# Will this change to a Trainium2 kernel pass its check?

The kernel runs 3 model parts in a row (pe, gru, lumina) on the 8 cores of one Trainium2 chip. It is written with Tile and Bass and kept as a source tree under src/, which a build step joins into one file. The check builds it, runs it in the instruction-level simulator with the race detector on, and compares the outputs with a reference. The source before the change passes.

## The change

~~~diff
--- a/src/common/consts.py
+++ b/src/common/consts.py
@@ -2,10 +2,7 @@
 import ml_dtypes
 from src.common.names import ALU, BF, F32, P
 ROWS = (
-    ("k_ident", 0, (P, P), BF, "start", "end"),
-    ("k_turn", 256, (P, P), BF, "start", "end"),
-    ("k_head", 512, (P, P), BF, "start", "end"),
-    ("k_ones", 768, (P, P), BF, "start", "end"),
+    ("k_mats", 0, (P, 4, P), BF, "start", "end"),
     ("k_minus", 1024, (P, P), F32, "start", "end"),
     ("k_neghalf", 3200, (P, 1), F32, "start", "end"),
     ("k_eps", 3232, (P, 4), F32, "start", "end"),
@@ -17,12 +14,13 @@
         turn[i + 1, i], turn[i, i + 1] = -1.0, 1.0
     head[:64, :64] = head[64:, 64:] = 1.0 / 64
     return np.concatenate([ident, turn, head, np.ones((P, P))], axis=1).astype(ml_dtypes.bfloat16)
+def name_matrices(sb):
+    sb.k_ident, sb.k_turn, sb.k_head, sb.k_ones = (sb.k_mats[:, i] for i in range(4))
 def load(k, batch):
     nc, sb = k.nc, k.sb
     packed = nc.inline_tensor(tables(), name="const_tables")
     minus = nc.inline_tensor((-np.eye(P)).astype(np.float32), name="const_minus")
-    for i, t in enumerate((sb.k_ident, sb.k_turn, sb.k_head, sb.k_ones)):
-        batch.load(nc.scalar, t[:, :], packed[:, i * P : (i + 1) * P])
+    batch.load(nc.scalar, sb.k_mats[:, :, :].rearrange("p a b -> p (a b)"), packed[:, :])
     batch.load(nc.scalar, sb.k_minus[:, :], minus[:, :])
     nc.gpsimd.memset(sb.k_neghalf[:, :], -0.5)
     for i, eps in enumerate(EPS_COLS):
--- a/src/common/norm.py
+++ b/src/common/norm.py
@@ -10,7 +10,8 @@
     k.act.after(k.pe, mark)
     m = k.act.mark(nc.scalar.activation(out=ln, in_=k.sb.bank(bank)[:, 0:n], func=ACT.Ln, scale=1.0 / width, bias=eps))
     k.act.after(k.act, m)
-    return k.act.mark(nc.scalar.activation(out=rstd, in_=ln, func=ACT.Exp, scale=-0.5))
+    m = k.act.mark(nc.scalar.activation(out=rstd, in_=ln, func=ACT.Exp, scale=-0.5))
+    return m
 def feature_norm(k, x, x_mark, parts, c, sq, ln, rstd, chunks, n, width, eps, banks, out, gain, bias, free=None):
     nc, sb = k.nc, k.sb
     total = sums(k, parts, banks[0], n)
--- a/src/common/rope.py
+++ b/src/common/rope.py
@@ -22,14 +22,15 @@
     cos = sin = done = turned = None
 def rotate(k, raw, raw_mark, n, cos, sin, bank, bank_free, t1, t2, before, outs, adder):
     nc, sb, r = k.nc, k.sb, Turn()
+    r.adder = adder
     ps = sb.bank(bank)[:, 0:n]
     for line in (k.pe, k.pool):
         line.after(*raw_mark)
     k.pe.after(*bank_free)
     r.turned = k.pe.mark(nc.tensor.matmul(ps, lhsT=sb.k_turn[:, :], rhs=raw, start=True, stop=True))
     if before:
-        k.pool.after(adder, before.done)
-        k.dve.after(adder, before.done)
+        k.pool.after(before.adder, before.done)
+        k.dve.after(before.adder, before.done)
     r.cos = k.pool.mark(nc.gpsimd.tensor_mul(t1, raw, cos))
     k.dve.after(k.pe, r.turned)
     r.sin = k.dve.mark(nc.vector.tensor_mul(t2, ps, sin))
--- a/src/common/vectors.py
+++ b/src/common/vectors.py
@@ -1,30 +1,29 @@
 from src.common.names import ALU, BF, F32, P
-EARLY = (("pe_g_a", 8), ("pe_b_a", 8), ("pe_b_q", 1), ("pe_b_k", 1))
-LATE = (
+LIST = (
     ("pe_b_o", 8), ("pe_ls_a", 8), ("pe_g_m", 8), ("pe_b_m", 8), ("pe_b_down", 8), ("pe_ls_m", 8), ("pe_b_up", 32),
     ("lumina_b_mod", 9), ("lumina_cond", 12),
 )
 HEADS = (("lumina_gq", "lumina_g_qn", "lumina_g_qn"), ("lumina_gk", "lumina_g_kn", "lumina_g_kn"), ("lumina_gqk", "lumina_g_qn", "lumina_g_kn"))
 COL, _n = {}, 0
-for _name, _rows in (*EARLY, *LATE):
+for _name, _rows in LIST:
     COL[_name] = (_n, _rows)
     _n += _rows
 for _name, _a, _b in HEADS:
     COL[_name] = (_n, 1)
     _n += 1
-N_EARLY, N_ALL = sum(n for _, n in EARLY), _n
+N_ALL = _n
 ROWS = (
-    ("v_early", 1536, (32, P), BF, "start", "qkv"),
-    ("v_late", 1792, (P, P), BF, "start", "att"),
+    ("v_rows", 1792, (P, P), BF, "start", "att"),
     ("v_cols", 2048, (P, P), F32, "start", "end"),
     ("v_bols", 2560, (P, 8), F32, "start", "end"),
     ("v_bdls", 2592, (P, 8), F32, "start", "end"),
     ("v_ba", 2624, (P, 8), BF, "start", "end"),
+    ("v_ga", 1536, (P, 8), BF, "start", "end"),
+    ("v_gaf", 1568, (P, 8), F32, "start", "end"),
     ("v_cqk", 2656, (P, 2), F32, "start", "end"),
-    ("v_bv", 2688, (1, P), BF, "start", "end"),
-    ("v_st", 2976, (P, 3, 2, 6), F32, "start", "end"),
-    ("v_mv", 3136, (P, 3, 2), F32, "start", "end"),
-    ("v_rs", 3168, (P, 3), F32, "start", "end"),
+    ("v_st", 1600, (P, 3, 2, 6), F32, "start", "end"),
+    ("v_mv", 1760, (P, 3, 2), F32, "start", "end"),
+    ("v_rs", 3840, (P, 3), F32, "start", "end"),
 )
 def col(k, name, i=0, count=1):
     at, rows = COL[name]
@@ -34,37 +33,28 @@
     flat = ap[:, :].flatten() if len(ap.shape) == 2 else ap[:]
     return flat.rearrange("(r p) -> r p", p=P)
 def load_early(k, batch):
-    at = 0
-    for name, n in EARLY:
-        batch.load(k.nc.sync, k.sb.v_early[at : at + n, :], rows_of(k.ins[name]))
-        at += n
-    batch.load(k.nc.sync, k.sb.v_bv[:, :], k.ins["pe_b_v"][:].rearrange("(r p) -> r p", r=1))
+    sb, ins, engine = k.sb, k.ins, k.nc.scalar
+    batch.load(engine, sb.v_ga[:, :], ins["pe_g_a"][:].rearrange("(p c) -> p c", c=8))
+    batch.load(engine, sb.v_ba[:, :], ins["pe_b_a"][:].rearrange("(p c) -> p c", c=8))
+    for i, name in enumerate(("pe_b_q", "pe_b_k", "pe_b_v")):
+        batch.load(engine, sb.v_bqkv[:, i], ins[name][:].rearrange("(r p) -> r p", r=1))
 def load_late(k, batch):
-    ins, engine = k.ins, k.nc.gpsimd
-    for name, n in LATE:
-        at = COL[name][0] - N_EARLY
-        batch.load(engine, k.sb.v_late[at : at + n, :], rows_of(ins[name]))
+    ins, engine = k.ins, k.nc.sync
+    for name, n in LIST:
+        batch.load(engine, k.sb.v_rows[COL[name][0] : COL[name][0] + n, :], rows_of(ins[name]))
     for name, a, b in HEADS:
-        at = COL[name][0] - N_EARLY
+        at = COL[name][0]
         for i, src in enumerate((a, b)):
-            batch.load(engine, k.sb.v_late[at : at + 1, 64 * i : 64 * i + 64], ins[src][:].rearrange("(r p) -> r p", r=1))
-def turn_early(k, batch, bank):
+            batch.load(engine, k.sb.v_rows[at : at + 1, 64 * i : 64 * i + 64], ins[src][:].rearrange("(r p) -> r p", r=1))
+def turn(k, batch, bank, free):
     nc, sb = k.nc, k.sb
-    ps = sb.bank_bf(bank)[:, 0:N_EARLY]
-    batch.done(k.pe)
-    m = k.pe.mark(nc.tensor.transpose(ps, sb.v_early[0:N_EARLY, :], sb.k_ident[0:N_EARLY, 0:N_EARLY]))
-    k.dve.after(k.pe, m)
-    nc.vector.tensor_copy(sb.v_ba[:, :], ps[:, 8:16])
-    return k.dve.mark(nc.vector.tensor_copy(sb.v_cols[:, 0:N_EARLY], ps))
-def turn_late(k, batch, bank, free):
-    nc, sb = k.nc, k.sb
-    n = N_ALL - N_EARLY
+    n = N_ALL
     ps = sb.bank_bf(bank)[:, 0:n]
     batch.done(k.pe)
     k.pe.after(*free)
-    m = k.pe.mark(nc.tensor.transpose(ps, sb.v_late[0:n, :], sb.k_ident[0:n, 0:n]))
+    m = k.pe.mark(nc.tensor.transpose(ps, sb.v_rows[0:n, :], sb.k_ident[0:n, 0:n]))
     k.dve.after(k.pe, m)
-    m = k.dve.mark(nc.vector.tensor_copy(sb.v_cols[:, N_EARLY:N_ALL], ps))
+    m = k.dve.mark(nc.vector.tensor_copy(sb.v_cols[:, 0:n], ps))
     k.dve.after(k.dve, m)
     nc.vector.tensor_mul(sb.v_bols[:, :], col(k, "pe_b_o", 0, 8), col(k, "pe_ls_a", 0, 8))
     return k.dve.mark(nc.vector.tensor_mul(sb.v_bdls[:, :], col(k, "pe_b_down", 0, 8), col(k, "pe_ls_m", 0, 8)))
--- a/src/main.py
+++ b/src/main.py
@@ -18,6 +18,7 @@
         self.stream, self.x = Stream(tc, self.sp), Exchange(tc, nc)
         self.up_done = {}
         self.sb = Arena(tc.nc, [*consts.ROWS, *vectors.ROWS, *pe_plan.ROWS, *gru_plan.ROWS, *lumina_plan.ROWS])
+        consts.name_matrices(self.sb)
 def input_shard_spec():
     by_column = (None, EIGHT)
     by_row = (EIGHT, None)
--- a/src/pe/attention.py
+++ b/src/pe/attention.py
@@ -12,9 +12,9 @@
     _, _, t0, n, _, _ = CHUNKS[j]
     tiles = n // P
     def unit(h, t, i):
-        q = sb.pe_qa[0:64, h, t0 + t * P : t0 + (t + 1) * P]
+        q = sb.pe_qa[:, h, t0 + t * P : t0 + (t + 1) * P]
         k0, width = PIECES[i]
-        softmax.max_unit(k, s.max_ring, q, sb.pe_ka[0:64, h], k0, width, sb.pe_m2[:, j % 2, h * 4 + t, i : i + 1])
+        softmax.max_unit(k, s.max_ring, q, sb.pe_ka[:, h], k0, width, sb.pe_m2[:, j % 2, h * 4 + t, i : i + 1])
     def finish():
         k.dve.after(*s.max_ring.read[s.max_ring.count - 1])
         for h in range(2):
@@ -34,7 +34,7 @@
             t, h = units[i]
             k.pe.after(k.act, s.rows[j, h])
             free = (k.pe, s.weighed.get((j - 1, t, h)))
-            scored[i] = softmax.score_unit(k, s.score_ring, sb.pe_qa[0:65, h, t0 : t0 + n], sb.pe_ka[0:65, h, t * P : (t + 1) * P], n, SCALE, probs[h][:, t, 0:n], free)
+            scored[i] = softmax.score_unit(k, s.score_ring, sb.pe_qa[:, h, t0 : t0 + n], sb.pe_ka[:, h, t * P : (t + 1) * P], n, SCALE, probs[h][:, t, 0:n], free)
         if beside:
             beside.pop(0)()
         if i >= 2:
@@ -56,10 +56,14 @@
         s.divided[j, h] = k.dve.mark(nc.vector.tensor_mul(sb.pe_mix[mine, :, own : own + each], src, rec))
     k.pool.after(k.dve, s.divided[j, 1])
     k.x.scatter(f"mix{j}", sb.pe_mixall[:, :, own : own + each], sb.pe_mix[:, :, own : own + each])
-def run(k, p, x_mark):
+def run(k, p):
     s = State()
-    k.pe.after(k.pool, p.turns[len(CHUNKS) - 1, 1].done)
-    k.pe.after(k.dve, x_mark)
+    last = len(CHUNKS) - 1
+    for i in range(len(CHUNKS)):
+        for which in range(2):
+            k.pe.after(p.turns[i, which].adder, p.turns[i, which].done)
+    k.pe.after(k.dve, p.values[last])
+    k.nc.scalar.preload_act_table_set("natural_log_exp_and_others")
     for unit in max_units(k, s, 0):
         unit()
     for j in range(len(CHUNKS)):
--- a/src/pe/first.py
+++ b/src/pe/first.py
@@ -1,39 +1,46 @@
-from src.common import rope, vectors
-from src.pe import load, norm, project
+from src.common import rope
+from src.pe import norm, project
 from src.pe.config import CHUNKS, TILES, columns
+LAST = {3: 0, 7: 1, 9: 2}
+def blank(k):
+    nc, sb = k.nc, k.sb
+    nc.vector.memset(sb.pe_va[:, :, 64:192], 1.0)
+    nc.vector.memset(sb.pe_qa[64:128, :, :], 0.0)
+    m = k.dve.mark(nc.vector.memset(sb.pe_ka[64:128, :, :], 0.0))
+    k.dve.after(k.dve, m)
+    return k.dve.mark(nc.vector.memset(sb.pe_ka[64:65, :, :], 1.0))
 def run(k, loads):
-    nc, sb = k.nc, k.sb
+    sb = k.sb
     n, p = norm.Norm(), project.Chunks()
-    nc.vector.memset(sb.pe_va[:, :, 64:192], 1.0)
-    ones = k.dve.mark(nc.vector.memset(sb.pe_ka[64:65, :, :], 1.0))
+    blank(k)
     loads.consts.done(k.pe)
-    cols = vectors.turn_early(k, loads.early, 0)
     norm.stats(k, n, 0, loads.x[0])
-    scaled, bias = project.fold(k, loads.qkv, cols)
     norm.rows(k, n, 0)
     norm.stats(k, n, 1, loads.x[1])
+    norm.rows(k, n, 1)
+    norm.scale(k, n, 0)
     norm.turn(k, n, 0, (0, 1))
-    norm.rows(k, n, 1)
-    loads.angles.done(k.pool)
-    jobs = [(sb.pe_angn[:, i, c[0] : c[0] + c[1]], columns(out, c)) for c in CHUNKS for i, out in enumerate((sb.pe_cosT, sb.pe_sinT))]
-    tables = rope.tables(k, jobs, sb.pe_angx, (4, 5))
+    scaled, bias = project.fold(k, loads.qkv, loads.early)
     marks = {}
-    for t in range(2, TILES + 3):
+    for t in range(2, TILES + 4):
         if t < TILES:
             norm.stats(k, n, t, loads.x[t])
+            norm.rows(k, n, t)
         if t - 1 < TILES:
+            norm.scale(k, n, t - 1)
             norm.turn(k, n, t - 1, (0, 1))
-        if t < TILES:
-            norm.rows(k, n, t)
-        if t - 3 in (3, 7, 9):
-            i = (3, 7, 9).index(t - 3)
-            project.turn(k, p, i, CHUNKS[i], tables)
+        if t == 3:
+            loads.angles.done(k.pool)
+            jobs = [(sb.pe_angn[:, i, c[0] : c[0] + c[1]], columns(out, c)) for c in CHUNKS for i, out in enumerate((sb.pe_cosT, sb.pe_sinT))]
+            tables = rope.tables(k, jobs, sb.pe_angx, (4, 5))
+        i = LAST.get(t - 3)
+        if i is not None:
+            project.turn(k, p, i, CHUNKS[i], tables, k.dve if i == 2 else k.pool)
             project.values(k, p, i, CHUNKS[i], marks[i][2], bias)
-        if t - 1 in (3, 7, 9):
-            i = (3, 7, 9).index(t - 1)
-            ready = [(k.act, n.copied[t - 1]), (k.dve, scaled)]
-            marks[i] = project.products(k, p, i, CHUNKS[i], ready)
+        i = LAST.get(t - 1)
+        if i is not None:
+            marks[i] = project.products(k, p, i, CHUNKS[i], [(k.act, n.copied[t - 1]), (k.dve, scaled)])
             project.raw(k, p, i, CHUNKS[i][3], marks[i])
-    k.norms, k.ones = n, ones
+    k.norms = n
     return p
 
--- a/src/pe/layer.py
+++ b/src/pe/layer.py
@@ -12,12 +12,12 @@
         self.x = [Batch(tc, f"x{t}") for t in range(TILES)]
 def start(k):
     loads = Loads(k)
-    vectors.load_early(k, loads.early)
     load.x_tiles(k, loads.x)
+    vectors.load_late(k, loads.late)
     consts.load(k, loads.consts)
     load.projection_weights(k, loads.qkv)
+    vectors.load_early(k, loads.early)
     load.angles(k, loads.angles)
-    vectors.load_late(k, loads.late)
     return loads
 def run(k):
     nc, sb = k.nc, k.sb
@@ -26,13 +26,14 @@
     for key, out, in_ in (*load.output_weights(k), *load.up_weights(k), *load.down_weights(k)[:5]):
         k.stream.push(key, out, in_)
     projected = first.run(k, loads)
-    k.sp.after(k.pool, projected.turns[2, 1].done)
+    for which in range(2):
+        k.sp.after(projected.turns[2, which].adder, projected.turns[2, which].done)
     load.own_rows(k, loads.own)
     for key, out, in_ in load.down_weights(k)[5:]:
-        k.stream.push(key, out, in_, [(k.pool, k.norms.rows[TILES - 1])])
-    late = vectors.turn_late(k, loads.late, 0, (k.act, k.norms.copied[8]))
-    x_mark = output.own_transposed(k, loads.own, (0, 1), ((k.dve, late), (k.act, k.norms.copied[9])))
-    s = attention.run(k, projected, x_mark)
+        k.stream.push(key, out, in_, [(k.dve, k.norms.rows[TILES - 1])])
+    s = attention.run(k, projected)
+    cols = vectors.turn(k, loads.late, 0, s.max_ring.read[s.max_ring.count - 2])
+    x_mark = output.own_transposed(k, loads.own, (2, 3), (s.max_ring.read[s.max_ring.count - 1],) * 2)
     h2 = output.run(k, x_mark, s)
     act, x2_mark = mlp.up(k, h2)
     gru_layer.prefetch(k)
--- a/src/pe/load.py
+++ b/src/pe/load.py
@@ -15,7 +15,7 @@
     batch.load(nc.sync, sb.pe_xo[0:32, 1], mine[0:1, 8:10].squeeze(0))
 def projection_weights(k, batch):
     for i, name in enumerate(("pe_w_q", "pe_w_k", "pe_w_v")):
-        batch.load(k.nc.scalar, k.sb.w_qkv[:, :, i * 128 : (i + 1) * 128], k.ins[name][:, :].rearrange("(k p) n -> p k n", p=128))
+        batch.load(k.nc.scalar, k.sb.w_qkv[:, i], k.ins[name][:, :].rearrange("(p k) n -> p k n", k=8))
 def output_weights(k):
     src = k.ins["pe_w_o"][:, :].rearrange("(k p) n -> p k n", p=128)
     return [(f"w_o{i}", k.sb.w_o[:, 4 * i : 4 * i + 4], src[:, 4 * i : 4 * i + 4]) for i in range(2)]
--- a/src/pe/norm.py
+++ b/src/pe/norm.py
@@ -3,12 +3,11 @@
 from src.pe.config import CHUNKS, EPS, KC
 class Norm:
     def __init__(self):
-        self.stats, self.rows, self.turned, self.copied = {}, {}, {}, {}
+        self.stats, self.roots, self.rows, self.turned, self.copied = {}, {}, {}, {}, {}
 def stats(k, s, t, x_batch):
     nc, sb, slot = k.nc, k.sb, t % 3
     x = sb.pe_x[:, t]
     x_batch.done(k.dve)
-    k.dve.after(k.pool, s.rows.get(t - 3))
     nc.vector.bn_stats(sb.v_st[:, slot, 0], x[:, 0:512])
     m = k.dve.mark(nc.vector.bn_stats(sb.v_st[:, slot, 1], x[:, 512:1024]))
     k.dve.after(k.dve, m)
@@ -18,18 +17,22 @@
     rs = sb.v_rs[:, slot : slot + 1]
     k.pool.after(k.dve, s.stats[t])
     k.pool.chain(nc.gpsimd.tensor_scalar_add(rs, sb.v_mv[:, slot, 1:2], EPS))
-    k.pool.chain(consts.inverse_root(k, rs, 1))
-    k.pool.after(k.pe, s.turned.get(t - 2))
-    s.rows[t] = k.pool.mark(
-        nc.gpsimd.tensor_scalar(out=sb.pe_hn[:, t % 2], in0=sb.pe_x[:, t], scalar1=sb.v_mv[:, slot, 0:1], scalar2=rs, op0=ALU.subtract, op1=ALU.mult)
+    s.roots[t] = k.pool.mark(consts.inverse_root(k, rs, 1))
+def scale(k, s, t):
+    nc, sb, slot = k.nc, k.sb, t % 3
+    k.dve.after(k.pool, s.roots[t])
+    k.dve.after(k.dve, s.stats[t])
+    k.dve.after(k.pe, s.turned.get(t - 2))
+    s.rows[t] = k.dve.mark(
+        nc.vector.tensor_scalar(out=sb.pe_hn[:, t % 2], in0=sb.pe_x[:, t], scalar1=sb.v_mv[:, slot, 0:1], scalar2=sb.v_rs[:, slot : slot + 1], op0=ALU.subtract, op1=ALU.mult)
     )
 def turn(k, s, t, banks):
     nc, sb, bank = k.nc, k.sb, banks[t % 2]
     ps = sb.bank_bf(bank).rearrange("p (k t) -> p k t", k=KC)
-    k.pe.after(k.pool, s.rows[t])
+    k.pe.after(k.dve, s.rows[t])
     k.pe.after(k.act, s.copied.get(t - 2))
     for c in range(KC):
-        inst = nc.tensor.transpose(ps[:, c], sb.pe_hn[:, t % 2, c * P : (c + 1) * P], sb.k_ident[:, :])
+        inst = nc.tensor.transpose(ps[:, c], sb.pe_hn[:, t % 2, c:1024:KC], sb.k_ident[:, :])
     s.turned[t] = k.pe.mark(inst)
     first, blocks, at, n, _, _ = CHUNKS[min(t // 4, 2)]
     dst = sb.pe_hT[:, :, at : at + n].rearrange("p k (c i b) -> p k i c b", c=8, i=blocks)[:, :, t - first]
--- a/src/pe/plan.py
+++ b/src/pe/plan.py
@@ -3,7 +3,7 @@
 X_TILES = W_DN + 45056
 DN_HEAD = 20
 ROWS = (
-    ("w_qkv", W_QKV, (P, 8, 384), BF, "start", "qkv"),
+    ("w_qkv", W_QKV, (P, 3, 8, P), BF, "start", "qkv"),
     ("w_o", W_O, (P, 8, 1024), BF, "start", "wo"),
     ("w_up", W_UP, (P, 8, 8, 512), BF, "start", "up"),
     ("w_dn", W_DN, (P, DN_HEAD, 1024), BF, "start", "down"),
@@ -21,6 +21,7 @@
     ("pe_cosT", A0 + 44544, (P, 1280), BF, "start", "qkv"),
     ("pe_sinT", A0 + 47104, (P, 1280), BF, "start", "qkv"),
     ("pe_mixall", A0 + 49664, (P, 8, 160), BF, "start", "wo"),
+    ("v_bqkv", A0 + 53504, (1, 3, P), BF, "start", "qkv"),
     ("pe_angn", A0 + 52224, (P, 2, 10, 32), BF, "start", "qkv"),
     ("pe_angx", W_DN + 43008, (P, 8, 2, 32, 2), BF, "start", "qkv"),
     ("pe_PT0", A0, (P, 10, 512), BF, "att", "att"),
--- a/src/pe/project.py
+++ b/src/pe/project.py
@@ -1,28 +1,30 @@
-from src.common import rope, vectors
+from src.common import rope
 from src.common.names import ACT, ALU, P
 from src.pe.config import CHUNKS, KC
 BANK_Q, BANK_K, BANKS_TURN, BANKS_V = 2, 3, (4, 5), (6, 7)
-def fold(k, weights, cols):
+def fold(k, weights, early):
     nc, sb = k.nc, k.sb
     weights.done(k.pe)
-    k.pe.after(k.dve, cols)
+    early.done(k.pe)
     ps, pv = sb.bank(BANK_Q), sb.bank(BANK_K)[:, 0:P]
     for i in range(2):
         for c in range(KC):
-            inst = nc.tensor.matmul(ps[:, i : i + 1], lhsT=sb.w_qkv[:, c, i * P : (i + 1) * P], rhs=sb.v_ba[:, c : c + 1], start=(c == 0), stop=(c == KC - 1))
+            nc.tensor.matmul(ps[:, i : i + 1], lhsT=sb.w_qkv[:, i, c], rhs=sb.v_ba[:, c : c + 1], start=(c == 0), stop=False)
+        inst = nc.tensor.matmul(ps[:, i : i + 1], lhsT=sb.v_bqkv[:, i], rhs=sb.k_ones[0:1, 0:1], start=False, stop=True)
     qk = k.pe.mark(inst)
     for c in range(KC):
-        nc.tensor.matmul(pv, lhsT=sb.v_ba[:, c : c + 1].broadcast_to([P, P]), rhs=sb.w_qkv[:, c, 256:384], start=(c == 0), stop=False)
-    v = k.pe.mark(nc.tensor.matmul(pv, lhsT=sb.k_ones[0:1, :], rhs=sb.v_bv[:, :], start=False, stop=True))
+        nc.tensor.matmul(pv, lhsT=sb.v_ba[:, c : c + 1].broadcast_to([P, P]), rhs=sb.w_qkv[:, 2, c], start=(c == 0), stop=False)
+    v = k.pe.mark(nc.tensor.matmul(pv, lhsT=sb.k_ones[0:1, :], rhs=sb.v_bqkv[:, 2], start=False, stop=True))
+    early.done(k.dve)
+    gains = k.dve.mark(nc.vector.tensor_copy(sb.v_gaf[:, :], sb.v_ga[:, :]))
     k.dve.after(k.pe, qk)
-    at = vectors.COL["pe_b_q"][0]
-    nc.vector.tensor_add(sb.v_cqk[:, :], ps[:, 0:2], sb.v_cols[:, at : at + 2])
+    nc.vector.tensor_copy(sb.v_cqk[:, :], ps[:, 0:2])
     k.act.after(k.pe, v)
     bias = k.act.mark(nc.scalar.copy(sb.pe_cvb[:, :], pv))
     k.dve.after(k.pe, v)
-    k.dve.after(k.dve, cols)
+    k.dve.after(k.dve, gains)
     for c in range(KC):
-        inst = nc.vector.tensor_scalar_mul(sb.w_qkv[:, c], sb.w_qkv[:, c], vectors.col(k, "pe_g_a", c))
+        inst = nc.vector.tensor_scalar_mul(sb.w_qkv[:, :, c], sb.w_qkv[:, :, c], sb.v_gaf[:, c : c + 1])
     return k.dve.mark(inst), bias
 class Chunks:
     def __init__(self):
@@ -37,14 +39,14 @@
         ps = sb.bank(bank)[:, 0:n]
         k.pe.after(k.act, s.raw.get((i - 1, which)))
         for c in range(KC):
-            inst = nc.tensor.matmul(ps, lhsT=sb.w_qkv[:, c, which * P : (which + 1) * P], rhs=sb.pe_hT[:, c, t0 : t0 + n], start=(c == 0), stop=(c == KC - 1))
+            inst = nc.tensor.matmul(ps, lhsT=sb.w_qkv[:, which, c], rhs=sb.pe_hT[:, c, t0 : t0 + n], start=(c == 0), stop=(c == KC - 1))
         marks.append(k.pe.mark(inst))
     ps = sb.bank(BANKS_V[i % 2])[:, 0:n]
     k.pe.after(k.dve, s.values.get(i - 2))
     for t in range(n // P):
         for c in range(KC):
             at = t0 + t * P
-            inst = nc.tensor.matmul(ps[:, t * P : (t + 1) * P], lhsT=sb.pe_hT[:, c, at : at + P], rhs=sb.w_qkv[:, c, 256:384], start=(c == 0), stop=(c == KC - 1))
+            inst = nc.tensor.matmul(ps[:, t * P : (t + 1) * P], lhsT=sb.pe_hT[:, c, at : at + P], rhs=sb.w_qkv[:, 2, c], start=(c == 0), stop=(c == KC - 1))
     marks.append(k.pe.mark(inst))
     return marks
 def raw(k, s, i, n, marks):
@@ -56,7 +58,7 @@
         s.raw[i, which] = k.act.mark(
             k.nc.scalar.activation(out=k.sb.pe_qb[:, which, 0:n], in_=k.sb.bank(bank)[:, 0:n], func=ACT.Identity, bias=k.sb.v_cqk[:, which : which + 1], scale=1.0)
         )
-def turn(k, s, i, chunk, tables):
+def turn(k, s, i, chunk, tables, adder):
     sb = k.sb
     _, _, t0, n, _, _ = chunk
     cols = slice(t0, t0 + n)
@@ -67,7 +69,7 @@
         before = s.turns.get((i - 1, which))
         s.turns[i, which] = rope.rotate(
             k, sb.pe_qb[:, which, 0:n], (k.act, s.raw[i, which]), n, sb.pe_cosT[:, cols], sb.pe_sinT[:, cols], BANKS_TURN[which],
-            (k.dve, before.sin if before else None), sb.pe_t1[:, which, 0:n], sb.pe_t2[:, which, 0:n], before, outs, k.pool,
+            (k.dve, before.sin if before else None), sb.pe_t1[:, which, 0:n], sb.pe_t2[:, which, 0:n], before, outs, adder,
         )
 def values(k, s, i, chunk, mark, bias):
     nc, sb = k.nc, k.sb
--- a/src/schedule.py
+++ b/src/schedule.py
@@ -9,7 +9,6 @@
         y, (wide, narrow), small = pe.run(k)
         y0.send(k, 0, 128, sb.pe_y0n[:, 0], (k.act, wide))
         y0.send(k, 128, 32, sb.pe_y0n[0:32, 1], (k.dve, narrow))
-        k.x.departed(k.pool, k.x.sent)
     with k.tc.tile_critical(name="gru_lumina"):
         lumina.prefetch_late(k)
         beside = lumina.Beside(k)
~~~

## Review

The change moves small tiles, swaps load engines and changes the waits of the first phase. Which files does src hold, so that the batches and lines of marks can be located?

~~~text
$ wc -l src/*
    1 src/NAME
  206 src/build.py
   29 src/common/arena.py
   32 src/common/consts.py
   26 src/common/exchange.py
   29 src/common/lines.py
    7 src/common/names.py
   37 src/common/norm.py
   19 src/common/results.py
   41 src/common/rope.py
   53 src/common/softmax.py
   23 src/common/stream.py
   70 src/common/vectors.py
    6 src/gru/config.py
   18 src/gru/layer.py
   18 src/gru/load.py
   21 src/gru/output.py
   23 src/gru/plan.py
   29 src/gru/state.py
   94 src/gru/steps.py
   40 src/lumina/attention.py
   10 src/lumina/config.py
   54 src/lumina/enter.py
   28 src/lumina/layer.py
   21 src/lumina/load.py
   51 src/lumina/mlp.py
   33 src/lumina/mod.py
   38 src/lumina/output.py
   56 src/lumina/plan.py
   62 src/lumina/project.py
   19 src/lumina/reduce.py
   34 src/main.py
   67 src/pe/attention.py
   13 src/pe/config.py
   38 src/pe/first.py
   42 src/pe/layer.py
   32 src/pe/load.py
   59 src/pe/mlp.py
   37 src/pe/norm.py
   49 src/pe/output.py
   44 src/pe/plan.py
   82 src/pe/project.py
   24 src/schedule.py
 1715 total
~~~

The listing named src/common/lines.py, the likely home of marks and waits. How do mark, after, chain and Batch work, and which semaphores do loads and engines increment?

~~~text
$ cat -n src/common/lines.py | sed -n '1,29p'
1	class Line:
2	    def __init__(self, tc, engine, name):
3	        self.e, self.name = engine, name
4	        self.sem = tc.alloc_semaphore(f"line_{name}")
5	        self.n = 0
6	        self.seen = {}
7	    def mark(self, inst):
8	        inst.then_inc(self.sem, 1)
9	        self.n += 1
10	        return self.n
11	    def chain(self, inst):
12	        value = self.mark(inst)
13	        self.after(self, value)
14	        return value
15	    def after(self, line, value):
16	        if value and self.seen.get(line.name, 0) < value:
17	            self.e.wait_ge(line.sem, value)
18	            self.seen[line.name] = value
19	class Batch:
20	    def __init__(self, tc, name):
21	        self.name, self.sem, self.n = name, tc.alloc_semaphore(f"batch_{name}"), 0
22	    def load(self, engine, out, in_):
23	        engine.dma_start(out=out, in_=in_).then_inc(self.sem, 16)
24	        self.n += 16
25	        return self
26	    def done(self, line):
27	        if line.seen.get(self.name, 0) < self.n:
28	            line.e.wait_ge(self.sem, self.n)
29	            line.seen[self.name] = self.n
~~~

lines.py counts each mark or DMA in build order. In src/pe/layer.py, what orders the late weights, own rows and the transposition of vectors, which now comes after the attention?

~~~text
$ cat -n src/pe/layer.py | sed -n '1,42p'
1	from src.common import consts, vectors
2	from src.common.lines import Batch
3	from src.gru import layer as gru_layer
4	from src.lumina import layer as lumina_layer
5	from src.pe import attention, first, load, mlp, output
6	from src.pe.config import TILES
7	class Loads:
8	    def __init__(self, k):
9	        tc = k.tc
10	        self.early, self.late, self.consts, self.qkv = (Batch(tc, n) for n in ("early", "late", "consts", "qkv"))
11	        self.angles, self.own = Batch(tc, "angles"), Batch(tc, "own")
12	        self.x = [Batch(tc, f"x{t}") for t in range(TILES)]
13	def start(k):
14	    loads = Loads(k)
15	    vectors.load_early(k, loads.early)
16	    load.x_tiles(k, loads.x)
17	    consts.load(k, loads.consts)
18	    load.projection_weights(k, loads.qkv)
19	    load.angles(k, loads.angles)
20	    vectors.load_late(k, loads.late)
21	    return loads
22	def run(k):
23	    nc, sb = k.nc, k.sb
24	    loads = start(k)
25	    loads.x[TILES - 1].done(k.sp)
26	    for key, out, in_ in (*load.output_weights(k), *load.up_weights(k), *load.down_weights(k)[:5]):
27	        k.stream.push(key, out, in_)
28	    projected = first.run(k, loads)
29	    k.sp.after(k.pool, projected.turns[2, 1].done)
30	    load.own_rows(k, loads.own)
31	    for key, out, in_ in load.down_weights(k)[5:]:
32	        k.stream.push(key, out, in_, [(k.pool, k.norms.rows[TILES - 1])])
33	    late = vectors.turn_late(k, loads.late, 0, (k.act, k.norms.copied[8]))
34	    x_mark = output.own_transposed(k, loads.own, (0, 1), ((k.dve, late), (k.act, k.norms.copied[9])))
35	    s = attention.run(k, projected, x_mark)
36	    h2 = output.run(k, x_mark, s)
37	    act, x2_mark = mlp.up(k, h2)
38	    gru_layer.prefetch(k)
39	    lumina_layer.prefetch_early(k)
40	    small = gru_layer.small_loads(k, [(k.pe, k.wo_done)])
41	    y = mlp.down(k, act, x2_mark)
42	    return y, mlp.rows(k, y), small
~~~

The layer shows the own rows load and the tail weights waiting on the last turn and on norms.rows, with own_transposed in front of the attention before the change. In the first phase, the new loop scales one tile behind rows. In src/pe/norm.py, which slots of v_st, v_mv, v_rs and pe_hn are reused and which waits guard the reuse?

~~~text
$ cat -n src/pe/norm.py | sed -n '1,37p'
1	from src.common import consts
2	from src.common.names import ALU, P
3	from src.pe.config import CHUNKS, EPS, KC
4	class Norm:
5	    def __init__(self):
6	        self.stats, self.rows, self.turned, self.copied = {}, {}, {}, {}
7	def stats(k, s, t, x_batch):
8	    nc, sb, slot = k.nc, k.sb, t % 3
9	    x = sb.pe_x[:, t]
10	    x_batch.done(k.dve)
11	    k.dve.after(k.pool, s.rows.get(t - 3))
12	    nc.vector.bn_stats(sb.v_st[:, slot, 0], x[:, 0:512])
13	    m = k.dve.mark(nc.vector.bn_stats(sb.v_st[:, slot, 1], x[:, 512:1024]))
14	    k.dve.after(k.dve, m)
15	    s.stats[t] = k.dve.mark(nc.vector.bn_aggr(sb.v_mv[:, slot], sb.v_st[:, slot].rearrange("p a b -> p (a b)")))
16	def rows(k, s, t):
17	    nc, sb, slot = k.nc, k.sb, t % 3
18	    rs = sb.v_rs[:, slot : slot + 1]
19	    k.pool.after(k.dve, s.stats[t])
20	    k.pool.chain(nc.gpsimd.tensor_scalar_add(rs, sb.v_mv[:, slot, 1:2], EPS))
21	    k.pool.chain(consts.inverse_root(k, rs, 1))
22	    k.pool.after(k.pe, s.turned.get(t - 2))
23	    s.rows[t] = k.pool.mark(
24	        nc.gpsimd.tensor_scalar(out=sb.pe_hn[:, t % 2], in0=sb.pe_x[:, t], scalar1=sb.v_mv[:, slot, 0:1], scalar2=rs, op0=ALU.subtract, op1=ALU.mult)
25	    )
26	def turn(k, s, t, banks):
27	    nc, sb, bank = k.nc, k.sb, banks[t % 2]
28	    ps = sb.bank_bf(bank).rearrange("p (k t) -> p k t", k=KC)
29	    k.pe.after(k.pool, s.rows[t])
30	    k.pe.after(k.act, s.copied.get(t - 2))
31	    for c in range(KC):
32	        inst = nc.tensor.transpose(ps[:, c], sb.pe_hn[:, t % 2, c * P : (c + 1) * P], sb.k_ident[:, :])
33	    s.turned[t] = k.pe.mark(inst)
34	    first, blocks, at, n, _, _ = CHUNKS[min(t // 4, 2)]
35	    dst = sb.pe_hT[:, :, at : at + n].rearrange("p k (c i b) -> p k i c b", c=8, i=blocks)[:, :, t - first]
36	    k.act.after(k.pe, s.turned[t])
37	    s.copied[t] = k.act.mark(nc.scalar.copy(dst, ps.rearrange("p k (c b) -> p k c b", b=16)))
~~~

The new order makes stats(t) follow scale(t-3), whose waits on roots[t-3] and turned[t-5] guard v_mv against the pool's read and pe_hn, while the DVE's wait for its own mark m in stats covers scale's own read of v_mv, and the pool's wait for stats[t] in rows(t) guards the reuse of v_rs. In src/pe/attention.py, which banks and marks do the rings use, and what reads rows 64 and above of pe_qa and pe_ka?

~~~text
$ cat -n src/pe/attention.py | sed -n '1,67p'
1	from src.common import softmax
2	from src.common.names import AXIS, P
3	from src.pe.config import CHUNKS, SCALE, TILES
4	PIECES = ((0, 640), (640, 640))
5	BANKS_MAX, BANKS_SCORE, BANKS_OUT = (0, 2), (4, 5), (6, 7)
6	class State:
7	    def __init__(self):
8	        self.max_ring, self.score_ring = softmax.Pass(BANKS_MAX), softmax.Pass(BANKS_SCORE)
9	        self.rows, self.max_done, self.weighed, self.divided = {}, {}, {}, {}
10	def max_units(k, s, j):
11	    sb, nc = k.sb, k.nc
12	    _, _, t0, n, _, _ = CHUNKS[j]
13	    tiles = n // P
14	    def unit(h, t, i):
15	        q = sb.pe_qa[0:64, h, t0 + t * P : t0 + (t + 1) * P]
16	        k0, width = PIECES[i]
17	        softmax.max_unit(k, s.max_ring, q, sb.pe_ka[0:64, h], k0, width, sb.pe_m2[:, j % 2, h * 4 + t, i : i + 1])
18	    def finish():
19	        k.dve.after(*s.max_ring.read[s.max_ring.count - 1])
20	        for h in range(2):
21	            m = sb.pe_m1[:, j % 2, 4 * h : 4 * h + tiles]
22	            mark = k.dve.mark(nc.vector.reduce_max(out=m, in_=sb.pe_m2[:, j % 2, 4 * h : 4 * h + tiles], axis=AXIS.X))
23	            s.rows[j, h] = softmax.max_rows(k, m, mark, tiles, s.max_ring, sb.pe_qa[64:65, h, t0 : t0 + n])
24	    units = [lambda h=h, t=t, i=i: unit(h, t, i) for h in range(2) for t in range(tiles) for i in range(2)]
25	    return units + [finish]
26	def weigh(k, s, j, beside):
27	    sb, nc = k.sb, k.nc
28	    _, _, t0, n, each, own = CHUNKS[j]
29	    probs = (sb.pe_PT0, sb.pe_PT1)
30	    units = [(t, h) for t in range(TILES) for h in range(2)]
31	    scored, beside = {}, list(beside)
32	    for i in range(len(units) + 2):
33	        if i < len(units):
34	            t, h = units[i]
35	            k.pe.after(k.act, s.rows[j, h])
36	            free = (k.pe, s.weighed.get((j - 1, t, h)))
37	            scored[i] = softmax.score_unit(k, s.score_ring, sb.pe_qa[0:65, h, t0 : t0 + n], sb.pe_ka[0:65, h, t * P : (t + 1) * P], n, SCALE, probs[h][:, t, 0:n], free)
38	        if beside:
39	            beside.pop(0)()
40	        if i >= 2:
41	            t, h = units[i - 2]
42	            if t == 0:
43	                k.pe.after(k.dve, s.divided.get((j - 1, h)))
44	            s.weighed[j, t, h] = softmax.value_unit(k, sb.bank(BANKS_OUT[h])[:, 0:n], sb.pe_va[:, t, h * P : h * P + P], probs[h][:, t, 0:n], scored[i - 2], t == 0, t == TILES - 1)
45	    for rest in beside:
46	        rest()
47	    last = TILES - 1
48	    outs = [(BANKS_OUT[h], s.weighed[j, last, h], h == 1) for h in range(2)]
49	    inverse = softmax.inverse_sums(k, outs, n, sb.pe_ln, sb.pe_rl, (k.dve, s.divided.get((j - 1, 1))))
50	    k.dve.after(k.act, inverse)
51	    for h in range(2):
52	        mine = slice(64 * h, 64 * h + 64)
53	        k.dve.after(k.pe, s.weighed[j, last, h])
54	        src = sb.bank(BANKS_OUT[h])[mine, 0:n].rearrange("p (c w) -> p c w", w=each)
55	        rec = sb.pe_rl[mine, 0:n].rearrange("p (c w) -> p c w", w=each)
56	        s.divided[j, h] = k.dve.mark(nc.vector.tensor_mul(sb.pe_mix[mine, :, own : own + each], src, rec))
57	    k.pool.after(k.dve, s.divided[j, 1])
58	    k.x.scatter(f"mix{j}", sb.pe_mixall[:, :, own : own + each], sb.pe_mix[:, :, own : own + each])
59	def run(k, p, x_mark):
60	    s = State()
61	    k.pe.after(k.pool, p.turns[len(CHUNKS) - 1, 1].done)
62	    k.pe.after(k.dve, x_mark)
63	    for unit in max_units(k, s, 0):
64	        unit()
65	    for j in range(len(CHUNKS)):
66	        weigh(k, s, j, max_units(k, s, j + 1) if j + 1 < len(CHUNKS) else ())
67	    return s
~~~

The attention reads row 64 of pe_qa as zero only while max_units of a chunk run before max_rows writes it, and it uses banks 0 to 3 for maxima. In src/common/softmax.py, how do Pass counts, banks and reads advance, and which engines mark them?

~~~text
$ cat -n src/common/softmax.py | sed -n '1,53p'
1	from src.common.names import ACT, AXIS, P
2	class Pass:
3	    def __init__(self, banks):
4	        self.banks, self.count, self.written, self.read = banks, 0, {}, {}
5	    def take(self, k):
6	        u = self.count
7	        self.count += 1
8	        if u >= len(self.banks):
9	            k.pe.after(*self.read[u - len(self.banks)])
10	        return u, self.banks[u % len(self.banks)]
11	def max_unit(k, ring, q, keys, k0, n, out):
12	    nc = k.nc
13	    u, bank = ring.take(k)
14	    ps = k.sb.bank(bank, 2)
15	    for at in range(0, n, 512):
16	        m = min(512, n - at)
17	        inst = nc.tensor.matmul(ps[:, at : at + m], lhsT=q, rhs=keys[:, k0 + at : k0 + at + m], start=True, stop=True)
18	    ring.written[u] = k.pe.mark(inst)
19	    k.dve.after(k.pe, ring.written[u])
20	    ring.read[u] = (k.dve, k.dve.mark(nc.vector.reduce_max(out=out, in_=ps[:, 0:n], axis=AXIS.X)))
21	def max_rows(k, m, mark, count, ring, q_row):
22	    nc = k.nc
23	    u, bank = ring.take(k)
24	    ps = k.sb.bank(bank)[64:65, 0 : count * P]
25	    k.pe.after(k.dve, mark)
26	    for i in range(count):
27	        inst = nc.tensor.matmul(ps[:, i * P : (i + 1) * P], lhsT=m[:, i : i + 1], rhs=k.sb.k_minus[:, :], start=True, stop=True)
28	    ring.written[u] = k.pe.mark(inst)
29	    k.act.after(k.pe, ring.written[u])
30	    ring.read[u] = (k.act, k.act.mark(nc.scalar.copy(q_row, ps)))
31	    return ring.read[u][1]
32	def score_unit(k, ring, q, keys, n, scale, probs, probs_free):
33	    nc = k.nc
34	    u, bank = ring.take(k)
35	    ps = k.sb.bank(bank)[:, 0:n]
36	    ring.written[u] = k.pe.mark(nc.tensor.matmul(ps, lhsT=keys, rhs=q, start=True, stop=True))
37	    k.act.after(k.pe, ring.written[u])
38	    k.act.after(*probs_free)
39	    ring.read[u] = (k.act, k.act.mark(nc.scalar.activation(out=probs, in_=ps, func=ACT.Exp, scale=scale)))
40	    return ring.read[u][1]
41	def value_unit(k, out, values, probs, probs_mark, first, last):
42	    k.pe.after(k.act, probs_mark)
43	    return k.pe.mark(k.nc.tensor.matmul(out, lhsT=values, rhs=probs, start=first, stop=last))
44	def inverse_sums(k, outs, n, lns, recips, free):
45	    nc, sb = k.nc, k.sb
46	    k.act.after(*free)
47	    for bank, mark, odd in outs:
48	        mine, sums = (slice(64, 128), slice(0, 64)) if odd else (slice(0, 64), slice(64, 128))
49	        k.act.after(k.pe, mark)
50	        inst = nc.scalar.activation(out=lns[mine, 0:n], in_=sb.bank(bank)[sums, 0:n], func=ACT.Ln)
51	    rows = slice(0, 128) if len(outs) == 2 else mine
52	    k.act.after(k.act, k.act.mark(inst))
53	    return k.act.mark(nc.scalar.activation(out=recips[rows, 0:n], in_=lns[rows, 0:n], func=ACT.Exp, scale=-1.0))
~~~

softmax.py shows each take of the max ring from the third on waiting for the read two steps back on the same bank pair. In src/pe/output.py, how does own_transposed use its banks, loads and pe_xT, and who waits for the columns of vectors?

~~~text
$ cat -n src/pe/output.py | sed -n '1,49p'
1	from src.common import norm, vectors
2	from src.common.names import ALU, P
3	from src.pe.config import EPS, KC, OWN, WIDTH
4	BANKS = (0, 1, 2, 3)
5	BANKS_NORM = (4, 5)
6	def own_transposed(k, batch, banks, free):
7	    nc, sb = k.nc, k.sb
8	    batch.done(k.pe)
9	    for half in range(2):
10	        ps = sb.bank_bf(banks[half])[:, 0 : 4 * OWN].rearrange("p (k t) -> p k t", k=4)
11	        k.pe.after(*free[half])
12	        for i in range(4):
13	            c = 4 * half + i
14	            nc.tensor.transpose(ps[:, i, 0:P], sb.pe_xo[:, 0, c * P : (c + 1) * P], sb.k_ident[:, :])
15	            inst = nc.tensor.transpose(ps[:, i, P:OWN], sb.pe_xo[0:32, 1, c * P : (c + 1) * P], sb.k_ident[0:32, 0:32])
16	        k.dve.after(k.pe, k.pe.mark(inst))
17	        mark = k.dve.mark(nc.vector.tensor_copy(sb.pe_xT[:, 4 * half : 4 * half + 4], ps))
18	    return mark
19	def run(k, x_mark, attention):
20	    nc, sb = k.nc, k.sb
21	    bias = sb.v_bols[:, :].unsqueeze(2).broadcast_to([P, KC, OWN])
22	    k.dve.after(k.dve, x_mark)
23	    for h in range(2):
24	        k.dve.after(k.pe, attention.weighed[2, 9, h])
25	    added = k.dve.mark(nc.vector.tensor_tensor(out=sb.pe_x2[:, :, :], in0=sb.pe_xT[:, :, :], in1=bias, op=ALU.add))
26	    for j in range(3):
27	        k.x.arrived(k.pe, f"mix{j}")
28	    for i in range(2):
29	        k.stream.wait(k.pe, f"w_o{i}")
30	    for line, mark in (attention.max_ring.read[u] for u in range(attention.max_ring.count - 2, attention.max_ring.count)):
31	        k.pe.after(line, mark)
32	    read, parts = {}, []
33	    for m in range(KC):
34	        ps = sb.bank(BANKS[m % 4])[:, 0:OWN]
35	        k.pe.after(k.dve, read.get(m - 4))
36	        for r in range(KC):
37	            inst = nc.tensor.matmul(ps, lhsT=sb.w_o[:, r, m * P : (m + 1) * P], rhs=sb.pe_mixall[:, r], start=(r == 0), stop=(r == KC - 1))
38	        k.dve.after(k.pe, k.pe.mark(inst))
39	        k.dve.after(k.dve, added)
40	        read[m] = k.dve.mark(
41	            nc.vector.scalar_tensor_tensor(out=sb.pe_x2[:, m], in0=ps, scalar=vectors.col(k, "pe_ls_a", m), in1=sb.pe_x2[:, m], op0=ALU.mult, op1=ALU.add)
42	        )
43	        k.act.after(k.dve, read[m])
44	        parts.append((sb.pe_x2b[:, m], k.act, k.act.mark(nc.scalar.copy(sb.pe_x2b[:, m], sb.pe_x2[:, m]))))
45	    k.wo_done = k.pe.n
46	    return norm.feature_norm(
47	        k, sb.pe_x2[:, :, :], read[KC - 1], parts, sb.pe_c[:, :, :], sb.pe_sq[:, :, :], sb.pe_rstd[:, 1], sb.pe_rstd[:, 0], KC, OWN, WIDTH,
48	        sb.k_eps[:, 0:1], BANKS_NORM, sb.pe_h2[:, :, :], lambda i: vectors.col(k, "pe_g_m", i), lambda i: vectors.col(k, "pe_b_m", i),
49	    )
~~~

Before the products of m below 4, output.py lines 26 to 37 make the PE wait for mix arrivals, w_o and ring reads, yet not for the copies that now read banks 0, 2 and 3 after the attention. In src/common/exchange.py, does arrived or scatter carry such a wait?

~~~text
$ cat -n src/common/exchange.py | sed -n '1,26p'
1	class Exchange:
2	    def __init__(self, tc, nc):
3	        self.tc, self.nc = tc, nc
4	        self.left, self.sent = tc.alloc_semaphore("exchange_left"), 0
5	        self.came = {}
6	    def send(self, key, dst, src, behind=None, **pattern):
7	        if behind:
8	            self.arrived(*behind)
9	        sem = self.tc.alloc_semaphore(f"came_{key}")
10	        self.nc.gpsimd.remote_dma_broadcast_einops(dst, src, sem, self.left, **pattern)
11	        self.sent += self.nc.gpsimd.remote_dma_broadcast_local_sem_inc
12	        self.came[key] = (sem, 16)
13	        return self.sent
14	    def gather(self, key, dst, src, behind=None):
15	        return self.send(key, dst, src, behind, repeat="R p f -> S p R f")
16	    def scatter(self, key, dst, src, behind=None):
17	        return self.send(key, dst, src, behind, rearrange="R p S f -> S p R f")
18	    def arrived(self, line, key):
19	        sem, value = self.came[key]
20	        if line.seen.get(key, 0) < value:
21	            line.e.wait_ge(sem, value)
22	            line.seen[key] = value
23	    def departed(self, line, sent):
24	        if line.seen.get("left", 0) < sent:
25	            line.e.wait_ge(self.left, sent)
26	            line.seen["left"] = sent
~~~

exchange.py shows arrived waiting on the came_ semaphores of sends by the gpsimd engine; neither it nor scatter adds a wait for the moved copies. In src/pe/project.py, do the moved products, turns and values keep their waits on banks 2 to 7?

~~~text
$ cat -n src/pe/project.py | sed -n '1,80p'
1	from src.common import rope, vectors
2	from src.common.names import ACT, ALU, P
3	from src.pe.config import CHUNKS, KC
4	BANK_Q, BANK_K, BANKS_TURN, BANKS_V = 2, 3, (4, 5), (6, 7)
5	def fold(k, weights, cols):
6	    nc, sb = k.nc, k.sb
7	    weights.done(k.pe)
8	    k.pe.after(k.dve, cols)
9	    ps, pv = sb.bank(BANK_Q), sb.bank(BANK_K)[:, 0:P]
10	    for i in range(2):
11	        for c in range(KC):
12	            inst = nc.tensor.matmul(ps[:, i : i + 1], lhsT=sb.w_qkv[:, c, i * P : (i + 1) * P], rhs=sb.v_ba[:, c : c + 1], start=(c == 0), stop=(c == KC - 1))
13	    qk = k.pe.mark(inst)
14	    for c in range(KC):
15	        nc.tensor.matmul(pv, lhsT=sb.v_ba[:, c : c + 1].broadcast_to([P, P]), rhs=sb.w_qkv[:, c, 256:384], start=(c == 0), stop=False)
16	    v = k.pe.mark(nc.tensor.matmul(pv, lhsT=sb.k_ones[0:1, :], rhs=sb.v_bv[:, :], start=False, stop=True))
17	    k.dve.after(k.pe, qk)
18	    at = vectors.COL["pe_b_q"][0]
19	    nc.vector.tensor_add(sb.v_cqk[:, :], ps[:, 0:2], sb.v_cols[:, at : at + 2])
20	    k.act.after(k.pe, v)
21	    bias = k.act.mark(nc.scalar.copy(sb.pe_cvb[:, :], pv))
22	    k.dve.after(k.pe, v)
23	    k.dve.after(k.dve, cols)
24	    for c in range(KC):
25	        inst = nc.vector.tensor_scalar_mul(sb.w_qkv[:, c], sb.w_qkv[:, c], vectors.col(k, "pe_g_a", c))
26	    return k.dve.mark(inst), bias
27	class Chunks:
28	    def __init__(self):
29	        self.raw, self.turns, self.values = {}, {}, {}
30	def products(k, s, i, chunk, ready):
31	    nc, sb = k.nc, k.sb
32	    _, _, t0, n, _, _ = chunk
33	    for line, mark in ready:
34	        k.pe.after(line, mark)
35	    marks = []
36	    for which, bank in enumerate((BANK_Q, BANK_K)):
37	        ps = sb.bank(bank)[:, 0:n]
38	        k.pe.after(k.act, s.raw.get((i - 1, which)))
39	        for c in range(KC):
40	            inst = nc.tensor.matmul(ps, lhsT=sb.w_qkv[:, c, which * P : (which + 1) * P], rhs=sb.pe_hT[:, c, t0 : t0 + n], start=(c == 0), stop=(c == KC - 1))
41	        marks.append(k.pe.mark(inst))
42	    ps = sb.bank(BANKS_V[i % 2])[:, 0:n]
43	    k.pe.after(k.dve, s.values.get(i - 2))
44	    for t in range(n // P):
45	        for c in range(KC):
46	            at = t0 + t * P
47	            inst = nc.tensor.matmul(ps[:, t * P : (t + 1) * P], lhsT=sb.pe_hT[:, c, at : at + P], rhs=sb.w_qkv[:, c, 256:384], start=(c == 0), stop=(c == KC - 1))
48	    marks.append(k.pe.mark(inst))
49	    return marks
50	def raw(k, s, i, n, marks):
51	    for which, bank in enumerate((BANK_Q, BANK_K)):
52	        k.act.after(k.pe, marks[which])
53	        before = s.turns.get((i - 1, which))
54	        if before:
55	            k.act.after(k.pool, before.cos)
56	        s.raw[i, which] = k.act.mark(
57	            k.nc.scalar.activation(out=k.sb.pe_qb[:, which, 0:n], in_=k.sb.bank(bank)[:, 0:n], func=ACT.Identity, bias=k.sb.v_cqk[:, which : which + 1], scale=1.0)
58	        )
59	def turn(k, s, i, chunk, tables):
60	    sb = k.sb
61	    _, _, t0, n, _, _ = chunk
62	    cols = slice(t0, t0 + n)
63	    k.pool.after(k.act, tables)
64	    k.dve.after(k.act, tables)
65	    for which, dst in enumerate((sb.pe_qa, sb.pe_ka)):
66	        outs = [(slice(0, 64), dst[0:64, 0, cols]), (slice(64, 128), dst[0:64, 1, cols])]
67	        before = s.turns.get((i - 1, which))
68	        s.turns[i, which] = rope.rotate(
69	            k, sb.pe_qb[:, which, 0:n], (k.act, s.raw[i, which]), n, sb.pe_cosT[:, cols], sb.pe_sinT[:, cols], BANKS_TURN[which],
70	            (k.dve, before.sin if before else None), sb.pe_t1[:, which, 0:n], sb.pe_t2[:, which, 0:n], before, outs, k.pool,
71	        )
72	def values(k, s, i, chunk, mark, bias):
73	    nc, sb = k.nc, k.sb
74	    _, _, t0, n, _, _ = chunk
75	    ps = sb.bank(BANKS_V[i % 2])[:, 0:n].rearrange("p (t f) -> p t f", f=P)
76	    a, tiles = t0 // P, n // P
77	    k.dve.after(k.pe, mark)
78	    k.dve.after(k.act, bias)
79	    for h, at in ((0, 0), (1, 192)):
80	        add = sb.pe_cvb[:, 64 * h : 64 * h + 64].unsqueeze(1).broadcast_to([P, tiles, 64])
~~~

project.py shows the products wait on raw[i-1] and values[i-2], raw waits on before.cos, and project.turn makes the pool and the DVE wait for tables. In src/common/rope.py, what frees banks 4 and 5 after the tables, and what do before.done and the adds order once the adder varies?

~~~text
$ cat -n src/common/rope.py | sed -n '1,41p'
1	from src.common.names import ALU, P
2	def tables(k, jobs, wide, banks):
3	    nc, sb = k.nc, k.sb
4	    turned, copied = {}, {}
5	    for g, (angles, out) in enumerate(jobs):
6	        n, slot = angles.shape[1], 4 * (g % 2)
7	        k.pool.after(k.pe, turned.get(g - 2))
8	        for h in range(2):
9	            src = angles.unsqueeze(3).broadcast_to([P, n, 32, 2])
10	            spread = k.pool.mark(nc.gpsimd.tensor_copy(wide[:, slot : slot + n, h], src))
11	        ps = sb.bank_bf(banks[g % 2])
12	        k.pe.after(k.pool, spread)
13	        k.pe.after(k.act, copied.get(g - 2))
14	        for t in range(n):
15	            src = wide[:, slot + t].rearrange("p h i two -> p (h i two)")
16	            inst = nc.tensor.transpose(ps[:, t * P : (t + 1) * P], src, sb.k_ident[:, :])
17	        turned[g] = k.pe.mark(inst)
18	        k.act.after(k.pe, turned[g])
19	        copied[g] = k.act.mark(nc.scalar.copy(out, ps[:, 0 : n * P].rearrange("p (t c b) -> p t c b", c=8, b=16)))
20	    return copied[len(jobs) - 1]
21	class Turn:
22	    cos = sin = done = turned = None
23	def rotate(k, raw, raw_mark, n, cos, sin, bank, bank_free, t1, t2, before, outs, adder):
24	    nc, sb, r = k.nc, k.sb, Turn()
25	    ps = sb.bank(bank)[:, 0:n]
26	    for line in (k.pe, k.pool):
27	        line.after(*raw_mark)
28	    k.pe.after(*bank_free)
29	    r.turned = k.pe.mark(nc.tensor.matmul(ps, lhsT=sb.k_turn[:, :], rhs=raw, start=True, stop=True))
30	    if before:
31	        k.pool.after(adder, before.done)
32	        k.dve.after(adder, before.done)
33	    r.cos = k.pool.mark(nc.gpsimd.tensor_mul(t1, raw, cos))
34	    k.dve.after(k.pe, r.turned)
35	    r.sin = k.dve.mark(nc.vector.tensor_mul(t2, ps, sin))
36	    adder.after(k.pool, r.cos)
37	    adder.after(k.dve, r.sin)
38	    for rows, dst in outs:
39	        inst = adder.e.tensor_tensor(out=dst, in0=t1[rows], in1=t2[rows], op=ALU.add)
40	        r.done = k.pool.chain(inst) if adder is k.pool else k.dve.mark(inst)
41	    return r
~~~

rope.py orders banks 4 and 5 by raw on the ACT after the last table copy, and before.adder keeps the waits on the pool for the third chunk. Does src/common/stream.py make its wait on w_o carry any wait of the PE for the DVE, which would order the first output products?

~~~text
$ cat -n src/common/stream.py | sed -n '1,23p'
1	LANES = 6
2	class Stream:
3	    def __init__(self, tc, sp):
4	        self.sp = sp
5	        self.sems = [tc.alloc_semaphore(f"stream_{i}") for i in range(LANES)]
6	        self.count = 0
7	        self.at = {}
8	    def push(self, key, out, in_, free=()):
9	        i, lane = self.count, self.count % LANES
10	        if i >= LANES:
11	            self.sp.e.wait_ge(self.sems[lane], 16 * (i // LANES))
12	        for line, mark in free:
13	            self.sp.after(line, mark)
14	        self.sp.e.dma_start(out=out, in_=in_).then_inc(self.sems[lane], 16)
15	        self.at[key] = i
16	        self.count += 1
17	    def wait(self, line, key):
18	        i = self.at[key]
19	        lane, value = i % LANES, 16 * (i // LANES + 1)
20	        name = f"stream_{lane}"
21	        if line.seen.get(name, 0) < value:
22	            line.e.wait_ge(self.sems[lane], value)
23	            line.seen[name] = value
~~~

stream.py lines 17 to 23 wait on stream lanes alone, and w_o is pushed without free marks before first.run, so w_o orders no DVE copy before the PE. Does the check report the lost wait of the PE on banks 0, 2 and 3?

## Verdict

1. The change moves vectors.turn (bank 0) and own_transposed (banks 2 and 3) from before attention.run to after it. Their DVE copies read those banks.
2. Before, attention.py line 62 made the PE wait for x_mark, the last of those copies. The change replaces it by a wait for p.values; output.py is unchanged.
3. Now output.py lines 26 to 37 make the PE wait for mix arrivals (sent after divided, before the copies), stream lanes (stream.py 17 to 23) and ring reads. The last two ring reads are ACT copies (softmax.py 30). For m below 4, read.get(m-4) is empty. The products of m=0, 2 and 3 thus overwrite banks 0, 2 and 3 with no order after the DVE copies. Line 22 makes only the DVE wait for x_mark. This weighs most and should fire.
4. Closed: v_mv by scale's wait on roots for the pool's read and by the DVE's wait for its own mark m in stats (norm.py 14) for scale's own read; pe_hn by scale's wait on turned, v_rs by the pool's wait for stats[t] (norm.py 19); banks 4 and 5 by raw after the table copies (rope.py 19, 26); row 64 stays zero until max_rows, after the maxima in PE order.

Forecast: data race.

## The check

~~~text
tile_stack_pe_gru_lumina.py: 41 modules, 1559 lines
E   concourse.bass_interp.WorkerRaceCondition: Worker process crashed during simulation: 1 (exit code 1), 2 (exit code 1), 4 (exit code 1), 5 (exit code 1), 6 (exit code 1), 7 (exit code 1), 8 (exit code 1)
E   Worker 1 raised bass_rust.PsumBankConflict: PSUM bank conflict (core 0): PE WRITE(psum_banks) and the earlier DVE READ(psum_banks) both use PSUM bank 0, partitions 0-31, and nothing orders them: the earlier instruction is DVE instruction #123 and engine PE is only synchronized with DVE instructions through #122. Two engines may not access one 2048-byte PSUM bank within the same 32-partition quadrant at the same time, reads included and whether or not their bytes overlap (here partitions 0-127 on DVE and 0-127 on PE): the bank is one single-ported RAM per partition and the hardware does not arbitrate. On trn2 the NEFF runs to completion and NRT reports TRAINIUM_NC_ERROR_TYPE_PSUM_COLLISION (NRT_EXEC_COMPLETED_WITH_ERR, code 1004), a colliding read can return corrupted data and a colliding Activation or DVE write is mostly dropped; measured for every pairing of a PE write, an Activation read or write and a DVE read or write in one block, clean across quadrants and across banks. Order the two with a semaphore wait, or put them on different banks. (neuron-cc's scheduler fences such p
E   Prior Instruction I-1466 : DVE TensorCopy wait:S[line_pe]>=200 out=[dt.float32@timed_kernel/v_cols_106_set:[[128, 128], [1, 104]]] in=[dt.bfloat16@psum_banks_set:[[8192, 128], [1, 104]]]  update:S[line_dve]++1 layer=timed_kernel
E   Current Instruction I-1498 :  PE Matmult wait:S[stream_1]>=16 out=[dt.float32@psum_banks_set:[[4096, 128], [1, 160]]] in=[dt.bfloat16@timed_kernel/pe_mixall_133_set:[[1280, 128], [1, 160]], dt.bfloat16@timed_kernel/w_o_117_set:[[8192, 128], [1, 128]]] start_tensor_calc=True stop_tensor_calc=False tile_size=(128, 128) tile_position=(0, 0)  layer=timed_kernel
E   Prior READ AP: PhysicalAccessPattern(ap=[[8192, 128], [1, 104]], offset=0, dtype=dt.bfloat16, dynamic_ap_info=None, memref='psum_banks', memsetref='psum_banks_set', shape_register=None, bass_ap=None)
E   Current WRITE AP: PhysicalAccessPattern(ap=[[4096, 128], [1, 160]], offset=0, dtype=dt.float32, dynamic_ap_info=None, memref='psum_banks', memsetref='psum_banks_set', shape_register=None, bass_ap=None)
E   Prior Instruction Traceback:
E     File "test_sim_stack_pe_gru_lumina.py", line 1161, in test_tile_stack_pe_gru_lumina
E       _rtest()
E     File "test_sim_stack_pe_gru_lumina.py", line 867, in test_tile_stack_pe_gru_lumina
E       _ret = tile_stack_pe_gru_lumina_kernel(tc, ins, outs)
E     File "src/main.py:35, in tile_stack_pe_gru_lumina_kernel
E       schedule__run(k)
E     File "src/schedule.py:9, in schedule__run
E       y, (wide, narrow), small = pe_layer__run(k)
E     File "src/pe/layer.py:35, in pe_layer__run
E       cols = common_vectors__turn(k, loads.late, 0, s.max_ring.read[s.max_ring.count - 2])
E     File "src/common/vectors.py:57, in common_vectors__turn
E       m = k.dve.mark(nc.vector.tensor_copy(sb.v_cols[:, 0:n], ps))
E   Current Instruction Traceback:
E     File "test_sim_stack_pe_gru_lumina.py", line 1161, in test_tile_stack_pe_gru_lumina
E       _rtest()
E     File "test_sim_stack_pe_gru_lumina.py", line 867, in test_tile_stack_pe_gru_lumina
E       _ret = tile_stack_pe_gru_lumina_kernel(tc, ins, outs)
E     File "src/main.py:35, in tile_stack_pe_gru_lumina_kernel
E       schedule__run(k)
E     File "src/schedule.py:9, in schedule__run
E       y, (wide, narrow), small = pe_layer__run(k)
E     File "src/pe/layer.py:37, in pe_layer__run
E       h2 = pe_output__run(k, x_mark, s)
E     File "src/pe/output.py:37, in pe_output__run
E       inst = nc.tensor.matmul(ps, lhsT=sb.w_o[:, r, m * common_names__P : (m + 1) * common_names__P], rhs=sb.pe_mixall[:, r], start=(r == 0), stop=(r == pe_config__KC - 1))
E   (The other workers' errors are in this exception's `raised`, and on stderr.)
1 failed
~~~

## Finding the cause

The check answered that the lost wait is reported: the PE product of src/pe/output.py line 37 writes bank 0 while the v_cols copy of src/common/vectors.py line 57 is not ordered before it. Does one PE wait for x_mark, the last of the copies, cure banks 0, 2 and 3 together?

PsumBankConflict on bank 0: the PE product at src/pe/output.py line 37 writes it, and nothing orders this write after the DVE tensor_copy of vectors.turn (src/common/vectors.py line 57), DVE instruction #123; the PE is synchronized through #122. The change to src/pe/layer.py moved vectors.turn (bank 0) and own_transposed (banks 2 and 3) after attention.run, and the change to attention.run dropped k.pe.after(k.dve, x_mark). Output.run still waits on the PE side for mix arrivals, w_o and the last ring reads, and read.get(m - 4) gives nothing for m below 4. The DVE alone waits for x_mark there. Since x_mark marks the second copy of own_transposed, later on the DVE than the v_cols copy, one PE wait for it covers all three banks.

~~~diff
--- a/src/pe/output.py
+++ b/src/pe/output.py
@@ -20,6 +20,7 @@
     nc, sb = k.nc, k.sb
     bias = sb.v_bols[:, :].unsqueeze(2).broadcast_to([P, KC, OWN])
     k.dve.after(k.dve, x_mark)
+    k.pe.after(k.dve, x_mark)
     for h in range(2):
         k.dve.after(k.pe, attention.weighed[2, 9, h])
     added = k.dve.mark(nc.vector.tensor_tensor(out=sb.pe_x2[:, :, :], in0=sb.pe_xT[:, :, :], in1=bias, op=ALU.add))
~~~

The conflict on bank 0 should go, and none should follow on banks 2 and 3, because the first output products then start after all the copies. The kernel likely passes; the dropped departed wait in src/schedule.py and the unread gru loads carry the remaining risk.

~~~text
tile_stack_pe_gru_lumina.py: 41 modules, 1560 lines
Relative error of output 0 in the simulator: 2.944e-03
Relative error of output 1 in the simulator: 3.910e-03
Relative error of output 2 in the simulator: 4.378e-03
1 passed
~~~

## Why

In src/pe/layer.py the change puts turn_late (now vectors.turn) and own_transposed after attention.run, and attention.run no longer makes the PE wait for x_mark. The DVE copy from PSUM bank 0 into v_cols is then followed by the product of m=0 in src/pe/output.py line 37, which writes bank 0 with no PE wait reaching that copy. The check raised PsumBankConflict on this pair: the copy was DVE instruction #123, the PE synchronized only through #122. With k.pe.after(k.dve, x_mark) in output.run the check passed. The message names bank 0 alone, so the runs do not isolate banks 2 and 3. In the versions that passed, a PE wait for the v_cols copy or a later DVE mark preceded the PE's next write of bank 0; in the failing one, none did.

Read before the verdict: src/common/lines.py:1-29, src/pe/layer.py:1-42, src/pe/norm.py:1-37, src/pe/attention.py:1-67, src/common/softmax.py:1-53, src/pe/output.py:1-49, src/common/exchange.py:1-26, src/pe/project.py:1-80, src/common/rope.py:1-41, src/common/stream.py:1-23.
